# Will this change to a Trainium2 kernel pass its check?

The kernel runs 3 model parts in a row (lintf, moonenc, read2) on the 8 cores of one Trainium2 chip. It is written with Tile and Bass and kept as a source tree under src/, which a build step joins into one file. The check builds it, runs it in the instruction-level simulator with the race detector on, and compares the outputs with a reference. The source before the change passes.

## The change

~~~diff
--- a/src/lintf/late.py
+++ b/src/lintf/late.py
@@ -3,23 +3,19 @@
 from src.lintf import config as C
 def columns(n):
     return slice(C.NEXT + C.LATE_N * n, C.NEXT + C.LATE_N * (n + 1))
-def sums(K, units):
-    L, M = K.l, K.lm
+def window(K, units):
+    pe, act, dve, L, M = K.pe, K.act, K.dve, K.l, K.lm
     for u in units:
         i, at = u // 2, columns(u % 2)
-        gaps.wait_bank(K.pe, M.bd, M.ba, C.LATE, u)
+        gaps.wait_bank(pe, M.bd, M.ba, C.LATE, u)
         acc = banks.bank(K.pairs, C.LATE[u][0])[:, : C.LATE_N]
-        mm.chain(K.pe, acc, [(L.hid[:, m, i * P : (i + 1) * P], L.wd[:, m, at]) for m in range(4)]).then_inc(M.bp, 1)
-def out(K, units):
-    L, M = K.l, K.lm
-    for u in units:
-        dst, acc = L.part[:, u // 2, columns(u % 2)], banks.bank(K.pairs, C.LATE[u][0])[:, : C.LATE_N]
+        mm.chain(pe, acc, [(L.hid[:, m, i * P : (i + 1) * P], L.wd[:, m, at]) for m in range(4)]).then_inc(M.bp, 1)
         if C.LATE[u][1] == "dve":
-            K.dve.wait_ge(M.bp, u + 1)
-            K.dve.tensor_copy(dst, acc).then_inc(M.bd, 1)
+            dve.wait_ge(M.bp, u + 1)
+            dve.tensor_copy(L.part[:, i, at], acc).then_inc(M.bd, 1)
         else:
-            K.act.wait_ge(M.bp, u + 1)
-            K.act.activation(dst, acc, AF.Copy).then_inc(M.ba, 1)
+            act.wait_ge(M.bp, u + 1)
+            act.activation(L.part[:, i, at], acc, AF.Copy).then_inc(M.ba, 1)
 def send(K, half):
     pool, L, M = K.pool, K.l, K.lm
     pool.wait_ge(K.mm.land_qkv0, 16)
--- a/src/moonenc/mlp.py
+++ b/src/moonenc/mlp.py
@@ -7,7 +7,7 @@
 def wait_load(K, name):
     n = N["m." + name]
     K.pe.wait_ge(K.ring[n % RING], 16 * (n // RING + 1))
-def merge(K, l, meanwhile, behind):
+def merge(K, l, meanwhile):
     pe, dve, M, T = K.pe, K.dve, K.m, K.mm
     pe0, dv0 = l * C.PE_C, l * C.DV_C
     pe.wait_ge(T.land_mix[l], 16)
@@ -27,7 +27,6 @@
     meanwhile()
     normed.rows(K, M.x[:], T.dvC, T.poC, l * C.PO_C, dv0 + 2)
     normed.turned(K, M.hM, C.GAIN + 2 * l + 1, 1, T.peC, T.acC, T.dvC, pe0 + 2, l * C.AC_C, dv0 + 2)
-    behind()
 def hidden(K, l):
     pe, act, M, T = K.pe, K.act, K.m, K.mm
     wait_load(K, f"up{l}")
--- a/src/moonenc/program.py
+++ b/src/moonenc/program.py
@@ -24,19 +24,17 @@
         K.dve.wait_ge(K.lm.y if l == 0 else T.dvC, 1 if l == 0 else C.DV_C)
         normed.rows(K, M.x0 if l == 0 else M.x[:], T.dvA, T.poA, l * C.PO_A, l * C.DV_A)
         if l == 0:
-            late.sums(K, LC.LATE_WINDOWS[0])
+            late.window(K, LC.LATE_WINDOWS[0])
             spin(4, 2)
         else:
-            fill.turns(K, WINDOWS[1])
+            fill.window(K, WINDOWS[1])
             spin(4, 4)
         normed.turned(K, M.hT, C.GAIN + 2 * l, 0, T.peA, T.acA, T.dvA, l * C.PE_A, l * C.AC_A, l * C.DV_A)
-        late.out(K, LC.LATE_WINDOWS[0]) if l == 0 else fill.out(K, WINDOWS[1])
         spin(4, 2)
         project.sums(K, l)
         project.turn_by_position(K, l)
         if l == 0:
-            late.sums(K, LC.LATE_WINDOWS[1])
-            late.out(K, LC.LATE_WINDOWS[1])
+            late.window(K, LC.LATE_WINDOWS[1])
             spin(0, 6)
             late.send(K, 0)
             late.wait_all(K, K.pe, LC.LATE_WINDOWS[1].stop)
@@ -46,16 +44,15 @@
             fill.wait_all(K, K.pe, WINDOWS[2].stop)
         attend.run(K, l)
         if l == 0:
-            late.sums(K, LC.LATE_WINDOWS[2])
-            late.out(K, LC.LATE_WINDOWS[2])
+            late.window(K, LC.LATE_WINDOWS[2])
             spin(0, 3)
-            mlp.merge(K, l, lambda: (late.sums(K, LC.LATE_WINDOWS[3]), spin(0, 6)), lambda: late.out(K, LC.LATE_WINDOWS[3]))
+            mlp.merge(K, l, lambda: (late.window(K, LC.LATE_WINDOWS[3]), spin(0, 6)))
             late.send(K, 1)
             late.wait_all(K, K.pe, 12)
         else:
             late.total(K, 1)
             spin(0, 3)
-            mlp.merge(K, l, lambda: (fill.turns(K, WINDOWS[3]), spin(0, 5), K.pe.wait_ge(K.lm.y, 3)), lambda: fill.out(K, WINDOWS[3]))
+            mlp.merge(K, l, lambda: (fill.window(K, WINDOWS[3]), spin(0, 5), K.pe.wait_ge(K.lm.y, 3)))
             fill.wait_all(K, K.pe, WINDOWS[3].stop)
         mlp.hidden(K, l)
         mlp.second(K, l)
--- a/src/order.py
+++ b/src/order.py
@@ -7,12 +7,12 @@
 OWN = ("l.xo", "m.cos", "m.sin")
 REST = (
     ("lm", "land_mix", 16), ("lm", "out_mix", 16), "m.up0", "m.b_up0",
-    ("lm", "land_h3", 16), ("lm", "out_h", 64), "r.tab0", "m.wq0", "m.wk0", "m.wv0", "m.wo0",
-    ("lm", "land_p3", 16), ("lm", "out_p", 64), "m.dn0",
-    ("mm", "land_qkv0", 16), ("mm", "out_qkv0", 16), "r.tab1", "m.wq1", "m.wk1", "m.wv1",
+    ("lm", "land_h3", 16), ("lm", "out_h", 64), "r.tab0", "m.wq0", "m.wk0", "m.wv0",
+    ("lm", "land_p3", 16), ("lm", "out_p", 64), "m.wo0", "r.tab1",
+    ("mm", "land_qkv0", 16), ("mm", "out_qkv0", 16), "m.dn0", "m.wq1", "m.wk1", "m.wv1",
     ("mm", "land_mix0", 16), ("mm", "out_mix0", 16), "r.tab2", ("mm", "peC", 2), "m.wo1", ("mm", "peC", 7), "m.up1", "m.b_up1",
-    ("mm", "peC", 8), "m.dn1", ("mm", "land_qkv1", 16), ("mm", "out_qkv1", 16), "r.tab3", "r.tab4",
-    ("mm", "land_mix1", 16), ("mm", "out_mix1", 16), "r.tab5", "r.gate", "r.up", "r.wd", "r.g_m", "r.g_out",
+    ("mm", "land_qkv1", 16), ("mm", "out_qkv1", 16), "m.dn1", "r.tab3",
+    ("mm", "land_mix1", 16), ("mm", "out_mix1", 16), "r.tab4", "r.tab5", "r.gate", "r.up", "r.wd", "r.g_m", "r.g_out",
 )
 N = {name: n for n, name in enumerate(EARLY + FIRST + OWN + tuple(x for x in REST if isinstance(x, str)))}
 
--- a/src/read2/fill.py
+++ b/src/read2/fill.py
@@ -18,13 +18,15 @@
         else:
             pairs = [(out[64 * (t // 4) : 64 * (t // 4) + 64, (t % 4) * P : (t % 4 + 1) * P], R.tab[:, g * C.TILES + t, 512:]) for t in range(C.TILES)]
         mm.turn(pe, K.c.ident, pairs).then_inc(K.rm.fp, 1)
-def out(K, units):
+def out(K, units, engine):
     R = K.r
     for u in units:
+        if C.FILL[u][1] != engine:
+            continue
         g, b = (u // 4, u % 4) if u < 24 else (u - 24, 4)
         src = banks.half(K.pairs, C.FILL[u][0])
         dst, src = (R.tabT[:, C.SLOT[g], b, :], src) if b < 4 else (R.tab4[:, g, :], src[:, :512])
-        if C.FILL[u][1] == "dve":
+        if engine == "dve":
             K.dve.wait_ge(K.rm.fp, u + 1)
             K.dve.tensor_copy(dst, src).then_inc(K.rm.fd, 1)
         else:
@@ -32,5 +34,6 @@
             K.act.activation(dst, src, AF.Copy).then_inc(K.rm.fa, 1)
 def window(K, units):
     turns(K, units)
-    out(K, units)
+    out(K, units, "act")
+    out(K, units, "dve")
 
~~~

## Review

The change merges late.sums and late.out into late.window, drops the behind callback of mlp.merge, and reorders the load list in src/order.py. Which files make up src/?

~~~text
$ wc -l src/*
    1 src/NAME
  206 src/build.py
   24 src/common/arena.py
    7 src/common/banks.py
   31 src/common/consts.py
    6 src/common/exchange.py
   13 src/common/gaps.py
   10 src/common/mm.py
    9 src/common/names.py
   13 src/common/norm.py
    5 src/common/softmax.py
   13 src/common/stream.py
   12 src/common/vectors.py
    6 src/common/warm.py
   12 src/lintf/config.py
   43 src/lintf/late.py
   30 src/lintf/loads.py
   80 src/lintf/merge.py
   84 src/lintf/mix.py
   73 src/lintf/mlp.py
   70 src/lintf/norm1.py
   50 src/lintf/plan.py
   75 src/lintf/program.py
   69 src/lintf/project.py
   12 src/main.py
  101 src/moonenc/attend.py
   11 src/moonenc/config.py
   21 src/moonenc/loads.py
   67 src/moonenc/mlp.py
   35 src/moonenc/normed.py
   44 src/moonenc/plan.py
   61 src/moonenc/program.py
   43 src/moonenc/project.py
   17 src/order.py
   43 src/read2/combine.py
   14 src/read2/config.py
   35 src/read2/fill.py
   16 src/read2/loads.py
   97 src/read2/mlp.py
   58 src/read2/plan.py
   27 src/read2/program.py
  106 src/read2/readout.py
   78 src/schedule.py
 1828 total
~~~

The listing gave the file set: there are loads.py files per stage plus common/stream.py. How does src/common/stream.py issue the list: with which waits and which ring semaphores?

~~~text
$ cat -n src/common/stream.py | sed -n '1,13p'
1	RING = 16
2	def ring(tc):
3	    return [tc.alloc_semaphore(f"load{k}") for k in range(RING)]
4	def run(queue, K, names, numbers, loads):
5	    for name in names:
6	        if not isinstance(name, str):
7	            marks, semaphore, count = name
8	            queue.wait_ge(getattr(getattr(K, marks), semaphore), count)
9	            continue
10	        n = numbers[name]
11	        if n >= RING:
12	            queue.wait_ge(K.ring[n % RING], 16 * (n // RING))
13	        queue.dma_start(*loads[name]).then_inc(K.ring[n % RING], 16)
~~~

stream.run issues the list in order on one queue, and REST loses ("mm", "peC", 8) before m.dn1, which now follows out_qkv1. Hazards: m.dn1 over live memory, a deadlock of list against marks, engine order in the merged windows. Which memory do m.dn0, m.dn1, m.wo0 and m.wo1 hold?

~~~text
$ cat -n src/moonenc/plan.py | sed -n '1,44p'
1	from src.common.arena import Zone
2	from src.common.names import BF, F32, P
3	from src.moonenc.config import D, HB, HID, KB, KP, OWN
4	class Plan:
5	    def __init__(self, nc, y):
6	        z = Zone(nc, "turnw", "m")
7	        self.w = {n: z.put("w" + n, [KP, KB, D], BF) for n in "qkvo"}
8	        self.up = z.put("up", [KP + 1, KB, HID], BF)
9	        self.dn = z.put("dn", [P, HB, D], BF)
10	        z = Zone(nc, "wo", "m")
11	        self.qkvA = z.put("qkvA", [P, 6, 156], BF, at=12288)
12	        self.mixA = z.put("mixA", [OWN, 8, 52], BF)
13	        z = Zone(nc, "keep", "m", span=21696)
14	        self.x0 = y[:, :D]
15	        self.x = z.put("x", [OWN, D], F32)
16	        self.xh = z.put("xh", [OWN, D], BF)
17	        self.hT = z.put("hT", [KP, KB, OWN], BF)
18	        self.hM = z.put("hM", [KP + 1, KB, OWN], BF)
19	        self.qkv = z.put("qkv", [OWN, 8, 3, 52], BF)
20	        self.qT = z.put("qT", [P, 768], BF)
21	        self.kT = z.put("kT", [P, 768], BF)
22	        self.tmp = z.put("tmp", [OWN, 4, 2, 8, 16], F32)
23	        z.at -= 4096
24	        self.pr = z.put("pr", [P, 2, 768], BF)
25	        self.pT = z.put("pT", [P, 2, 6, P], BF)
26	        self.mix = z.put("mix", [P, 6, 52], BF)
27	        self.mT = z.put("mT", [KP, KB, OWN], BF)
28	        self.hid = z.put("hid", [P, HB, OWN], BF)
29	        self.y = z.put("y", [OWN, D], BF)
30	        self.st = z.put("st", [OWN, 1, 6], F32)
31	        self.mv = z.put("mv", [OWN, 2], F32)
32	        self.rstd = z.put("rstd", [OWN, 1], F32)
33	        self.nm = z.put("nm", [P, 6], F32)
34	        self.rs = z.put("rs", [P, 6], F32)
35	NAMES = ("peA", "acA", "dvA", "poA", "peB", "acB", "dvB", "sc", "mx", "ex", "tn", "evd", "eva", "va", "peC", "acC", "dvC", "poC", "vec")
36	class Marks:
37	    def __init__(self, tc):
38	        for n in NAMES:
39	            setattr(self, n, tc.alloc_semaphore("m_" + n))
40	        self.land_qkv = [tc.alloc_semaphore(f"m_land_qkv{l}", fresh=True) for l in range(2)]
41	        self.land_qkv0, self.land_qkv1 = self.land_qkv
42	        self.land_mix = [tc.alloc_semaphore(f"m_land_mix{l}", fresh=True) for l in range(2)]
43	        self.land_mix0, self.land_mix1 = self.land_mix
44	        self.out_qkv0, self.out_qkv1, self.out_mix0, self.out_mix1 = (tc.alloc_semaphore(f"m_out{n}") for n in range(4))
~~~

plan.py line 9 gives one dn tile in zone turnw, and line 7 one wo, so both layers share each. Which readers of K.m.dn, K.m.up and K.m.wo in src/moonenc/mlp.py come before which peC increments, and where does the merged window stand in merge?

~~~text
$ cat -n src/moonenc/mlp.py | sed -n '1,67p'
1	from src.common import banks, mm, warm
2	from src.common.names import AF, OP, P
3	from src.common.stream import RING
4	from src.moonenc import config as C
5	from src.moonenc import normed
6	from src.order import N
7	def wait_load(K, name):
8	    n = N["m." + name]
9	    K.pe.wait_ge(K.ring[n % RING], 16 * (n // RING + 1))
10	def merge(K, l, meanwhile, behind):
11	    pe, dve, M, T = K.pe, K.dve, K.m, K.mm
12	    pe0, dv0 = l * C.PE_C, l * C.DV_C
13	    pe.wait_ge(T.land_mix[l], 16)
14	    x = M.mixA[:].rearrange("p s e -> p (s e)").rearrange("p (c b) -> p b c", b=4)
15	    out = banks.half(K.pairs, 0)
16	    mm.turn(pe, K.c.ident, [(out[: C.KP, b * C.OWN : (b + 1) * C.OWN], x[:, b, :]) for b in range(4)]).then_inc(T.peC, 1)
17	    dve.wait_ge(T.peC, pe0 + 1)
18	    dve.tensor_copy(M.mT[:].rearrange("p b t -> p (b t)"), out[: C.KP, : 4 * C.OWN]).then_inc(T.dvC, 1)
19	    wait_load(K, f"wo{l}")
20	    warm.spin(pe, K.c.ident, banks.bank(K.pairs, 6), 2)
21	    pe.wait_ge(T.dvC, dv0 + 1)
22	    acc = banks.bank(K.pairs, 1)[: C.OWN, : C.D]
23	    mm.chain(pe, acc, [(M.mT[:, b, :], M.w["o"][:, b, :]) for b in range(C.KB)]).then_inc(T.peC, 1)
24	    dve.wait_ge(T.peC, pe0 + 2)
25	    dve.tensor_tensor(M.x[:], acc, M.x0 if l == 0 else M.x[:], OP.add).then_inc(T.dvC, 1)
26	    dve.wait_ge(T.dvC, dv0 + 2)
27	    meanwhile()
28	    normed.rows(K, M.x[:], T.dvC, T.poC, l * C.PO_C, dv0 + 2)
29	    normed.turned(K, M.hM, C.GAIN + 2 * l + 1, 1, T.peC, T.acC, T.dvC, pe0 + 2, l * C.AC_C, dv0 + 2)
30	    behind()
31	def hidden(K, l):
32	    pe, act, M, T = K.pe, K.act, K.m, K.mm
33	    wait_load(K, f"up{l}")
34	    wait_load(K, f"b_up{l}")
35	    warm.spin(pe, K.c.ident, banks.bank(K.pairs, 6), 2)
36	    pe.wait_ge(T.dvC, l * C.DV_C + 8)
37	    pe.wait_ge(T.acC, l * C.AC_C + 2)
38	    m = 0
39	    for g, count in enumerate(C.UP):
40	        acc = banks.bank(K.pairs, 4 + g)
41	        for n in range(count):
42	            pairs = []
43	            for b in range(C.KB):
44	                k = C.KP + (b == C.KB - 1)
45	                pairs.append((M.up[:k, b, :].rearrange("p (c m) -> p m c", m=C.HB)[:, m + n, :], M.hM[:k, b, :]))
46	            last = mm.chain(pe, acc[:, n * C.OWN : (n + 1) * C.OWN], pairs)
47	        last.then_inc(T.peC, 1)
48	        act.wait_ge(T.peC, l * C.PE_C + 5 + g)
49	        dst = M.hid[:, m : m + count, :].rearrange("p m t -> p (m t)")
50	        act.activation(dst, acc[:, : count * C.OWN], AF.Gelu_apprx_tanh).then_inc(T.acC, 1)
51	        m += count
52	    act.preload_act_table(AF.Exp)
53	def second(K, l):
54	    pe, dve, M, T = K.pe, K.dve, K.m, K.mm
55	    acc = banks.bank(K.pairs, 0)[: C.OWN, : C.D]
56	    row = slice(C.ROW, C.ROW + 1)
57	    wait_load(K, "b_dn")
58	    mm.chain(pe, acc, [(K.c.ones[row, : C.OWN], K.c.rows[row, l * C.D : (l + 1) * C.D])], stop=False)
59	    wait_load(K, f"dn{l}")
60	    m = 0
61	    for g, count in enumerate(C.UP):
62	        pe.wait_ge(T.acC, l * C.AC_C + 3 + g)
63	        last = mm.chain(pe, acc, [(M.hid[:, m + n, :], M.dn[:, m + n, :]) for n in range(count)], start=False, stop=g == 2)
64	        m += count
65	    last.then_inc(T.peC, 1)
66	    dve.wait_ge(T.peC, l * C.PE_C + 8)
67	    dve.tensor_tensor(M.x[:] if l == 0 else M.y[:], acc, M.x[:], OP.add).then_inc(T.dvC, 1)
~~~

mlp.py line 65 is peC increment 8, after the dn reads on line 63, and line 59 waits by N, so renumbering is followed there. r.tab1 now precedes land_qkv0 and r.tab4 follows out_mix1. What do C.FILL and the other constants of the r stage in src/read2/config.py hold, so that each fill unit can be matched to a table and an engine?

~~~text
$ cat -n src/read2/config.py | sed -n '1,14p'
1	D, WIDE, EXTRA, HID, OWN, EPS = 576, 416, 160, 192, 16, 1e-6
2	KB, KP = 6, 96
3	GROUPS, TILES = 6, 8
4	HALF = 288
5	SLOT = (1, 2, 3, 0, 4, 5)
6	_WINDOWS = (
7	    ((5, "act"), (6, "dve"), (5, "act"), (6, "dve")),
8	    ((5, "act"), (7, "act"), (6, "act")), ((5, "act"), (7, "dve"), (6, "dve"), (5, "act"), (7, "dve")), ((5, "act"), (7, "act"), (6, "act")),
9	    ((5, "act"), (7, "act"), (6, "act"), (4, "dve"), (5, "act"), (7, "dve"), (6, "act"), (4, "dve"), (5, "dve"), (7, "act")),
10	    ((6, "act"), (7, "dve")), ((6, "act"), (7, "dve"), (6, "dve")),
11	)
12	FILL = sum(_WINDOWS, ())
13	_ENDS = [sum(map(len, _WINDOWS[: n + 1])) for n in range(len(_WINDOWS))]
14	WINDOWS = [range(end - len(w), end) for w, end in zip(_WINDOWS, _ENDS)]
~~~

config.py puts tab4 units 16 to 19 in window 4. Which engine orders does src/moonenc/program.py set around each window, before and after the late.send and wait_all lines?

~~~text
$ cat -n src/moonenc/program.py | sed -n '1,61p'
1	from src.common import banks, warm
2	from src.lintf import config as LC
3	from src.lintf import late
4	from src.moonenc import attend, mlp, normed, project
5	from src.moonenc import config as C
6	from src.read2 import fill
7	from src.read2.config import WINDOWS
8	def prepare(K):
9	    K.pool.memset(K.m.hM[96:, 3, :], 1.0).then_inc(K.mm.vec, 1)
10	    for n, t in enumerate((K.m.qT, K.m.kT)):
11	        K.pool.wait_ge(K.mm.vec, 3 + n)
12	        K.pool.memset(t[:], 0.0).then_inc(K.mm.vec, 1)
13	def run(K):
14	    M, T = K.m, K.mm
15	    def spin(bank, count):
16	        warm.spin(K.pe, K.c.ident, banks.bank(K.pairs, bank), count)
17	    for n, sends in (("ready", 1), ("mix", 1), ("h", 4), ("p", 4)):
18	        K.pool.wait_ge(getattr(K.lm, "out_" + n), 16 * sends)
19	    K.pool.sem_inc(T.vec, 1)
20	    for e in (K.pe, K.act, K.dve):
21	        e.wait_ge(T.vec, 6)
22	    fill.wait_all(K, K.pe, WINDOWS[0].stop)
23	    for l in range(2):
24	        K.dve.wait_ge(K.lm.y if l == 0 else T.dvC, 1 if l == 0 else C.DV_C)
25	        normed.rows(K, M.x0 if l == 0 else M.x[:], T.dvA, T.poA, l * C.PO_A, l * C.DV_A)
26	        if l == 0:
27	            late.sums(K, LC.LATE_WINDOWS[0])
28	            spin(4, 2)
29	        else:
30	            fill.turns(K, WINDOWS[1])
31	            spin(4, 4)
32	        normed.turned(K, M.hT, C.GAIN + 2 * l, 0, T.peA, T.acA, T.dvA, l * C.PE_A, l * C.AC_A, l * C.DV_A)
33	        late.out(K, LC.LATE_WINDOWS[0]) if l == 0 else fill.out(K, WINDOWS[1])
34	        spin(4, 2)
35	        project.sums(K, l)
36	        project.turn_by_position(K, l)
37	        if l == 0:
38	            late.sums(K, LC.LATE_WINDOWS[1])
39	            late.out(K, LC.LATE_WINDOWS[1])
40	            spin(0, 6)
41	            late.send(K, 0)
42	            late.wait_all(K, K.pe, LC.LATE_WINDOWS[1].stop)
43	        else:
44	            fill.window(K, WINDOWS[2])
45	            spin(0, 6)
46	            fill.wait_all(K, K.pe, WINDOWS[2].stop)
47	        attend.run(K, l)
48	        if l == 0:
49	            late.sums(K, LC.LATE_WINDOWS[2])
50	            late.out(K, LC.LATE_WINDOWS[2])
51	            spin(0, 3)
52	            mlp.merge(K, l, lambda: (late.sums(K, LC.LATE_WINDOWS[3]), spin(0, 6)), lambda: late.out(K, LC.LATE_WINDOWS[3]))
53	            late.send(K, 1)
54	            late.wait_all(K, K.pe, 12)
55	        else:
56	            late.total(K, 1)
57	            spin(0, 3)
58	            mlp.merge(K, l, lambda: (fill.turns(K, WINDOWS[3]), spin(0, 5), K.pe.wait_ge(K.lm.y, 3)), lambda: fill.out(K, WINDOWS[3]))
59	            fill.wait_all(K, K.pe, WINDOWS[3].stop)
60	        mlp.hidden(K, l)
61	        mlp.second(K, l)
~~~

Callers of fill.out on lines 33 and 58 are changed. Hazard: the wait_all before mlp.hidden followed normed.turned on the engines, and hidden spins on bank 6 (mlp.py line 35) before its dvC wait. Which banks does normed.turned read?

~~~text
$ cat -n src/moonenc/normed.py | sed -n '1,35p'
1	from src.common import banks, mm, norm
2	from src.common.names import AF, OP
3	from src.moonenc import config as C
4	def rows(K, x, dv, po, po0, dv0, meanwhile=None):
5	    dve, pool, M = K.dve, K.pool, K.m
6	    var = M.mv[:, 1:2]
7	    norm.moments(dve, M.st, x, C.D).then_inc(dv, 1)
8	    dve.wait_ge(dv, dv0 + 1)
9	    dve.bn_aggr(M.mv[:], M.st[:]).then_inc(dv, 1)
10	    dve.wait_ge(dv, dv0 + 2)
11	    dve.tensor_scalar(var, var, C.EPS, None, OP.add).then_inc(dv, 1)
12	    pool.wait_ge(dv, dv0 + 3)
13	    norm.inverse(pool, M.rstd[:], var, K.c.half[: C.OWN]).then_inc(po, 1)
14	    if meanwhile:
15	        meanwhile()
16	    dve.wait_ge(po, po0 + 1)
17	    norm.center(dve, M.xh[:], x, M.mv[:, 0:1], M.rstd[:]).then_inc(dv, 1)
18	def turned(K, out, gain, pair, pe, ac, dv, pe0, ac0, dv0):
19	    x = K.m.xh[:].rearrange("p (c b) -> p b c", b=4)
20	    K.pe.wait_ge(dv, dv0 + 4)
21	    for n in range(2):
22	        bank = banks.half(K.pairs, 2 * pair + n)
23	        pairs = [(bank[: C.KP, b * C.OWN : (b + 1) * C.OWN], x[:, 2 * n + b, :]) for b in range(2)]
24	        mm.turn(K.pe, K.c.ident, pairs).then_inc(pe, 1)
25	    for n, engine, mark in ((0, K.dve, dv), (1, K.act, ac)):
26	        bank = banks.half(K.pairs, 2 * pair + n)
27	        engine.wait_ge(pe, pe0 + n + 1)
28	        for b in range(2):
29	            src, dst = bank[: C.KP, b * C.OWN : (b + 1) * C.OWN], out[: C.KP, 2 * n + b, :]
30	            at = gain + 4 * (2 * n + b)
31	            g = K.c.cols[: C.KP, at : at + 1]
32	            if n == 0:
33	                K.dve.tensor_scalar(dst, src, g, None, OP.mult).then_inc(mark, 1)
34	            else:
35	                K.act.activation(dst, src, AF.Copy, scale=g).then_inc(mark, 1)
~~~

normed.turned with pair 1 reads banks 2 and 3, hidden spins on bank 6 and waits dvC 8 and acC 2 before its chains, so the bank hazard there closes. Which bank and engine does each late unit take in src/lintf/config.py?

~~~text
$ cat -n src/lintf/config.py | sed -n '1,12p'
1	D, TILES, KB, EPS = 1024, 6, 8, 1e-5
2	HALF = 384
3	OWN = 96
4	PIECES = ((0, 1), (1, 1), (2, 2), (4, 2))
5	SENDS = ((0, 2), (2, 2), (4, 1), (5, 1))
6	NEXT, LATE_N = 416, 304
7	LATE = ((5, "act"), (7, "act"), (6, "act"), (5, "act"), (7, "dve"), (6, "act"), (5, "dve"), (7, "dve"), (4, "act"), (5, "dve"), (7, "act"), (6, "act"))
8	LATE_WINDOWS = (range(0, 3), range(3, 7), range(7, 10), range(10, 12))
9	G_A, B_A, G_M, B_M = ([4 * j + v for j in range(8)] for v in range(4))
10	B_UP = 48
11	VEC, VEC_UP = 0, 64
12	ROW_O, ROW_D, ROW_QK = 0, 32, 96
~~~

In windows 0 and 3 of late and 1 and 3 of fill each unit is "act". What do project.sums and turn_by_position wait for, and which banks do they write, after the first windows?

~~~text
$ cat -n src/moonenc/project.py | sed -n '1,43p'
1	from src.common import banks, exchange, mm
2	from src.common.names import AF, OP
3	from src.common.stream import RING
4	from src.moonenc import config as C
5	from src.order import N
6	def tables(K):
7	    pool, c, M = K.pool, K.c, K.mm
8	    for n in ("cos", "sin"):
9	        pool.wait_ge(K.ring[N["m." + n] % RING], 16 * (N["m." + n] // RING + 1))
10	    pool.tensor_scalar(c.turn[:, 0], c.turn_raw[:], C.SCALE, None, OP.mult).then_inc(M.vec, 1)
11	    pool.tensor_copy(c.turn[:, 1], c.turn_raw[:]).then_inc(M.vec, 1)
12	def sums(K, l):
13	    pe, M, T = K.pe, K.m, K.mm
14	    pe.wait_ge(T.dvA, l * C.DV_A + 6)
15	    pe.wait_ge(T.acA, l * C.AC_A + 2)
16	    for n, name in enumerate("qkv"):
17	        load = N[f"m.w{name}{l}"]
18	        pe.wait_ge(K.ring[load % RING], 16 * (load // RING + 1))
19	        mm.chain(pe, banks.bank(K.pairs, 2 + n)[: C.OWN, : C.D], [(M.hT[:, b, :], M.w[name][:, b, :]) for b in range(C.KB)]).then_inc(T.peA, 1)
20	def turn_by_position(K, l):
21	    act, dve, pool, M, T = K.act, K.dve, K.pool, K.m, K.mm
22	    pe0, ac0, dv0 = l * C.PE_A, l * C.AC_A, l * C.DV_A
23	    qk = K.pairs[1][: C.OWN, :, : C.D].rearrange("p t (h e) -> p t h e", e=C.E)
24	    for n in range(2):
25	        act.wait_ge(T.peA, pe0 + 3 + n)
26	        act.activation(M.qkv[:, :, n, 32:], qk[:, n, :, 32:], AF.Copy, scale=C.SCALE if n == 0 else 1.0).then_inc(T.acA, 1)
27	    v = banks.bank(K.pairs, 4)[: C.OWN, : C.D].rearrange("p (h e) -> p h e", e=C.E)
28	    act.wait_ge(T.peA, pe0 + 5)
29	    act.activation(M.qkv[:, :, 2, :], v, AF.Copy).then_inc(T.acA, 1)
30	    src = qk[:, :, :, :32].rearrange("p t h (m two) -> p two t h m", two=2)
31	    dst = M.qkv[:, :, 0:2, :32].rearrange("p h t (m two) -> p two t h m", two=2)
32	    cos, sin = (K.c.turn[:, :, n, :].unsqueeze(2).to_broadcast([C.OWN, 2, 8, 16]) for n in range(2))
33	    dve.wait_ge(T.vec, 2)
34	    dve.wait_ge(T.acA, ac0 + 4)
35	    for n, (part, table) in enumerate(((0, cos), (1, sin), (1, cos), (0, sin))):
36	        dve.tensor_tensor(M.tmp[:, n], src[:, part], table, OP.mult).then_inc(T.dvA, 1)
37	    for n, op in enumerate((OP.subtract, OP.add)):
38	        dve.wait_ge(T.dvA, dv0 + 8 + 2 * n)
39	        dve.tensor_tensor(dst[:, n], M.tmp[:, 2 * n], M.tmp[:, 2 * n + 1], op).then_inc(T.dvA, 1)
40	    pool.wait_ge(T.dvA, dv0 + 12)
41	    pool.wait_ge(T.acA, ac0 + 5)
42	    src = M.qkv[:].rearrange("p h t e -> p h (t e)")
43	    exchange.scatter(pool, M.qkvA[:], src, T.land_qkv[l], getattr(T, f"out_qkv{l}"), "R (i r) S c -> S (R r) i c", r=16)
~~~

What does read2/program.py wait on before and around windows 4 to 6, where tab4 and tab5 are needed?

~~~text
$ cat -n src/read2/program.py | sed -n '1,27p'
1	from src.common import banks, warm
2	from src.read2 import combine, fill, mlp, readout
3	from src.read2.config import WINDOWS
4	def enter(K):
5	    def spin(count):
6	        warm.spin(K.pe, K.c.ident, banks.bank(K.pairs, 3), count)
7	    K.pool.wait_ge(K.lm.out_b, 16 * 2)
8	    K.pool.sem_inc(K.mm.vec, 1)
9	    for e in (K.act, K.dve):
10	        e.wait_ge(K.mm.vec, 7)
11	    K.dve.wait_ge(K.mm.dvC, 18)
12	    mlp.enter(K)
13	    fill.window(K, WINDOWS[4])
14	    spin(1)
15	    mlp.hidden(K)
16	    spin(4)
17	    mlp.partial(K)
18	    fill.window(K, WINDOWS[5])
19	    mlp.residual(K)
20	    spin(2)
21	    mlp.total(K)
22	    fill.window(K, WINDOWS[6])
23	    spin(2)
24	def leave(K):
25	    readout.run(K)
26	    combine.mixer(K)
27	    combine.result(K)
~~~

read2/program.py needs tab4 in window 4, after merge(1). Where does attend.run send mix1, and what does its pool stream wait for?

~~~text
$ cat -n src/moonenc/attend.py | sed -n '61,101p'
61	def values(K, l, i):
62	    pe, M, T = K.pe, K.m, K.mm
63	    a, d = moved(l, i)
64	    pe.wait_ge(T.eva, a)
65	    pe.wait_ge(T.evd, d)
66	    out = banks.bank(K.pairs, 6)[:, i * 52 : (i + 1) * 52]
67	    mm.chain(pe, out, [(M.pT[:, i % 2, t, :], M.qkvA[:, t, 104:156]) for t in range(6)]).then_inc(T.va, 1)
68	def divided(K, l):
69	    dve, pool, M, T = K.dve, K.pool, K.m, K.mm
70	    dve.wait_ge(T.ex, 6 * l + 6)
71	    dve.reciprocal(M.rs[:], M.rs[:]).then_inc(T.dvB, 1)
72	    dve.wait_ge(T.va, 6 * l + 6)
73	    dve.wait_ge(T.dvB, l * C.DV_B + 4)
74	    out = banks.bank(K.pairs, 6)[:, :312].rearrange("p (i e) -> p i e", e=52)
75	    dve.tensor_tensor(M.mix[:], out, M.rs[:].unsqueeze(2).to_broadcast([P, 6, 52]), OP.mult).then_inc(T.dvB, 1)
76	    pool.wait_ge(T.dvB, l * C.DV_B + 5)
77	    exchange.scatter(pool, M.mixA[:], M.mix[:], T.land_mix[l], getattr(T, f"out_mix{l}"), "R (S r) i e -> S (i r) R e", r=16)
78	def run(K, l):
79	    def spin(count):
80	        warm.spin(K.pe, K.c.ident, banks.bank(K.pairs, 7), count)
81	    heads(K, l)
82	    for i in range(2):
83	        scores(K, l, i)
84	        row_max(K, l, i)
85	    spin(3)
86	    for i in range(C.TILES):
87	        weights(K, l, i)
88	        if i and i - 1 in C.ON_ACT:
89	            out_of_psum(K, l, i - 1)
90	        if i + 2 < C.TILES:
91	            scores(K, l, i + 2)
92	            row_max(K, l, i + 2)
93	        turned(K, l, i)
94	        if i not in C.ON_ACT:
95	            out_of_psum(K, l, i)
96	        if i:
97	            values(K, l, i - 1)
98	        spin(1)
99	    values(K, l, C.TILES - 1)
100	    divided(K, l)
101	    K.act.preload_act_table(AF.Gelu_apprx_tanh)
~~~

attend.py lines 76 to 77 send mix1 on pool after dvB, before merge(1) begins. Which values do PE_C, DV_C, AC_C and the other stage counts have in src/moonenc/config.py, which the peC, acC and dvC waits use?

~~~text
$ cat -n src/moonenc/config.py | sed -n '1,11p'
1	D, HEADS, E, TILES, OWN, EPS = 416, 8, 52, 6, 96, 1e-5
2	KB, KP, HB = 4, 104, 13
3	HID = 1664
4	SCALE = 0.138675049
5	UP = (5, 5, 3)
6	ON_ACT = (1, 4)
7	GAIN, VEC = 32, 32
8	ROW = 64
9	PE_A, AC_A, DV_A, PO_A = 5, 5, 12, 1
10	PE_B, AC_B, DV_B = 4, 1, 5
11	PE_C, AC_C, DV_C, PO_C = 8, 5, 9, 1
~~~

config.py gives DV_C 9, PE_C 8. Counts and unit engines were read; inner rules of build.py were not. Does the changed kernel pass the check?

## Verdict

1. The change moves late and fill copies ahead of normed.turned (in mlp.merge ahead of normed.rows too), splits fill.out by engine, and reorders REST. The PE order stays the same. The moved units (late windows 0 and 3, fill windows 1 and 3) are each "act", so ACT order changes there.
2. Deadlock: the moved copies wait for bp or fp, raised by PE sums or turns that stand before normed.turned on PE. tab1 and tab3 are listed before anything that needs those copies. tab4 now follows out_mix1, but window 4 uses it first; attend.py line 77 sends mix1 before merge(1). Closed.
3. PSUM: the wait_all before mlp.hidden no longer implies that ACT ended normed.turned. normed.turned reads banks 0 and 1, or 2 and 3. project.sums waits dvA +6 and acA +2; hidden waits dvC +8 and acC +2, and its earlier spin uses bank 6. Closed.
4. m.dn1 over dn0: peC 8 guarded it. Now out_qkv1 does: second(0) peC 8, dve dvC 9, rows and turned of layer 1, peA, acA and dvA, pool scatter. This is the heaviest risk, and it is ordered.
5. Ring: m.wo0 and m.dn0 load later; their consumers take N, and stream.run awaits load n-16. Closed.
6. The rules inside build.py were not read and stay open, likely harmless.

Forecast: passes.

## The check

~~~text
tile_stack_lintf_moonenc_read2.py: 41 modules, 1659 lines
Relative error of output 0 in the simulator: 3.094e-03
Relative error of output 1 in the simulator: 3.559e-03
Relative error of output 2 in the simulator: 8.994e-03
1 passed
~~~

## What the pass rests on

The check passed, so the changed kernel fits the forecast; it does not show why. The choice weighed most is the place of m.dn1 after land_qkv1 and out_qkv1 in src/order.py, which now stands in for peC 8. With m.dn1 put ahead of these two marks and the load numbers unchanged, what does the check report?

Both layers use the tile M.dn. In second, PE reads dn0 from it until peC 8 of layer 0. The marks land_qkv1 and out_qkv1 hold the load of m.dn1 until the layer 1 projections have been sent, which follows second(0) through dvC 9 and pool. With m.dn1 ahead of the marks, the last mark before it is peC 7, which PE raises at the end of hidden(0), before the reads of dn0 end. The DMA can then write M.dn while PE reads it, so the race detector should report a data race on m_dn.

~~~diff
--- a/src/order.py
+++ b/src/order.py
@@ -11,7 +11,7 @@
     ("lm", "land_p3", 16), ("lm", "out_p", 64), "m.wo0", "r.tab1",
     ("mm", "land_qkv0", 16), ("mm", "out_qkv0", 16), "m.dn0", "m.wq1", "m.wk1", "m.wv1",
     ("mm", "land_mix0", 16), ("mm", "out_mix0", 16), "r.tab2", ("mm", "peC", 2), "m.wo1", ("mm", "peC", 7), "m.up1", "m.b_up1",
-    ("mm", "land_qkv1", 16), ("mm", "out_qkv1", 16), "m.dn1", "r.tab3",
+    "m.dn1", ("mm", "land_qkv1", 16), ("mm", "out_qkv1", 16), "r.tab3",
     ("mm", "land_mix1", 16), ("mm", "out_mix1", 16), "r.tab4", "r.tab5", "r.gate", "r.up", "r.wd", "r.g_m", "r.g_out",
 )
 N = {name: n for n, name in enumerate(EARLY + FIRST + OWN + tuple(x for x in REST if isinstance(x, str)))}
~~~

Data race: the simulator's race detector likely stops the run with RaceCondition on m_dn, between the DMA write of m.dn1 on the sync queue and the PE matmul reads of dn0 in second(0).

~~~text
tile_stack_lintf_moonenc_read2.py: 41 modules, 1659 lines
E   concourse.bass_interp.WorkerRaceCondition: Worker process crashed during simulation: 1 (exit code 1), 2 (exit code 1), 3 (exit code 1), 4 (exit code 1), 5 (exit code 1), 6 (exit code 1), 7 (exit code 1), 8 (exit code 1)
E   Worker 1 raised bass_rust.RaceCondition: Single-core race (core 0)
E   WRITE(timed_kernel/m_dn_143) without proper synchronization with prior op READ(timed_kernel/m_dn_143) which is PE instruction #752, but this WRITE is only synchronized with PE instructions through #750. The current op is SDMA packets on HWDGE queue of SP (qSPDynamicHW) engines 0,1,2,3,4,5,6,7,8,9,10,11,12,13,14,15 (#43 on engine 0).
E   Prior Instruction I-1696 :  PE Matmult wait:S[m_acC]>=3 out=[dt.float32@pair0_set:[[1024, 96], [1, 416]]] in=[dt.bfloat16@timed_kernel/m_dn_143_set:[[5408, 128], [1, 416]], dt.bfloat16@timed_kernel/m_hid_158_set:[[1248, 128], [1, 96]]] start_tensor_calc=False stop_tensor_calc=False tile_size=(128, 128) tile_position=(0, 0)  layer=timed_kernel
E   Current Instruction I-300 :  SP DMACopy wait:S[load15]>=32 out=[dt.bfloat16@timed_kernel/m_dn_143_set:[[5408, 128], [1, 5408]]] in=[dt.bfloat16@moonenc_w_down_set+692224:[[5408, 128], [1, 5408]]] queue=qSPDynamicHW mode=Copy oob_is_err=True cce_op=AluOpType.bypass single_packet=False ant_dge_precooked=True  update:S[load15]+=16 layer=timed_kernel
E   Prior READ AP: PhysicalAccessPattern(ap=[[5408, 128], [1, 416]], offset=0, dtype=dt.bfloat16, dynamic_ap_info=None, memref='timed_kernel/m_dn_143', memsetref='timed_kernel/m_dn_143_set', shape_register=None, bass_ap=None)
E   Current WRITE AP: PhysicalAccessPattern(ap=[[5408, 128], [1, 5408]], offset=0, dtype=dt.bfloat16, dynamic_ap_info=None, memref='timed_kernel/m_dn_143', memsetref='timed_kernel/m_dn_143_set', shape_register=None, bass_ap=None)
E   Shadow view of prior READ:1226
E   Shadow view of current WRITE:1021
E   Prior Instruction Traceback:
E     File "test_sim_stack_lintf_moonenc_read2.py", line 1161, in test_tile_stack_lintf_moonenc_read2
E       _rtest()
E     File "test_sim_stack_lintf_moonenc_read2.py", line 867, in test_tile_stack_lintf_moonenc_read2
E       _ret = tile_stack_lintf_moonenc_read2_kernel(tc, ins, outs)
E     File "src/main.py:12, in tile_stack_lintf_moonenc_read2_kernel
E       schedule__run(tc, ins, outs)
E     File "src/schedule.py:62, in schedule__run
E       moonenc_program__run(K)
E     File "src/moonenc/program.py:58, in moonenc_program__run
E       moonenc_mlp__second(K, l)
E     File "src/moonenc/mlp.py:62, in moonenc_mlp__second
E       last = common_mm__chain(pe, acc, [(M.hid[:, m + n, :], M.dn[:, m + n, :]) for n in range(count)], start=False, stop=g == 2)
E     File "src/common/mm.py:4, in common_mm__chain
E       last = pe.matmul(out, lhsT, rhs, start=start and n == 0, stop=stop and n == len(pairs) - 1, skip_group_check=True)
E   Current Instruction Traceback:
E     File "test_sim_stack_lintf_moonenc_read2.py", line 1161, in test_tile_stack_lintf_moonenc_read2
E       _rtest()
E     File "test_sim_stack_lintf_moonenc_read2.py", line 867, in test_tile_stack_lintf_moonenc_read2
E       _ret = tile_stack_lintf_moonenc_read2_kernel(tc, ins, outs)
E     File "src/main.py:12, in tile_stack_lintf_moonenc_read2_kernel
E       schedule__run(tc, ins, outs)
E     File "src/schedule.py:60, in schedule__run
E       schedule__weights(K)
E     File "src/schedule.py:36, in schedule__weights
E       common_stream__run(K.sp, K, order__OWN + order__REST, order__N, loads)
E     File "src/common/stream.py:13, in common_stream__run
E       queue.dma_start(*loads[name]).then_inc(K.ring[n % common_stream__RING], 16)
E   caused by RuntimeError: in instruction I-300: OpDebugInfo(OpDebugInfoData { op_name: None, tensorizer_id: None, filename: Some("tile_stack_lintf_moonenc_read2.py"), lineno: Some(298), bass_funcname: Some("common_stream__run"), kernel_name: Some("test_tile_stack_lintf_moonenc_read2:timed_kernel"), 
E   (The other workers' errors are in this exception's `raised`, and on stderr.)
1 failed
~~~

## Why

Both layers use the one tile M.dn declared in src/moonenc/plan.py, so m.dn1 overwrites what second(0) reads. In src/order.py the change drops the mark peC 8 and puts m.dn1 after land_qkv1 and out_qkv1. By the printed code, the layer 1 send follows second(0) through dvC, the layer 1 projections and pool. With m.dn1 moved ahead of both marks, worker 1 raised RaceCondition: the m_dn write was synchronized with PE only through #750, and the prior read was PE #752. That run does not isolate which of the two marks suffices, and no run isolates the moved ACT copies or the other loads. In these runs, the m_dn reload held with land_qkv1 and out_qkv1 ahead of it, and raced with peC 7 as the last mark.

Read before the verdict: src/common/stream.py:1-13, src/moonenc/plan.py:1-44, src/moonenc/mlp.py:1-67, src/read2/config.py:1-14, src/moonenc/program.py:1-61, src/moonenc/normed.py:1-35, src/lintf/config.py:1-12, src/moonenc/project.py:1-43, src/read2/program.py:1-27, src/moonenc/attend.py:61-101, src/moonenc/config.py:1-11.
